# Will this change to a Trainium2 kernel pass its check?

The kernel runs 3 model parts in a row (wan, longf, mobilellm) on the 8 cores of one Trainium2 chip. It is written with Tile and Bass and kept as a source tree under src/, which a build step joins into one file. The check builds it, runs it in the instruction-level simulator with the race detector on, and compares the outputs with a reference. The source before the change passes.

## The change

~~~diff
--- a/src/common/attend.py
+++ b/src/common/attend.py
@@ -117,8 +117,6 @@
                 self.turn(n - 2)
             if 0 <= n - 3 <= last:
                 self.mix(n - 3)
-                if not self.wide:
-                    warm(self.kit, self.s, 3 + (n - 3) % 2, 1)
     def finish(self, *read):
         kit, s = self.kit, self.s
         s.finish(s.dve, kit.sb["att_stat"], kit.sb["diag"], *kit.ps, kit.sb["ident"], kit.sb["prob_t"])
--- a/src/mobilellm/project.py
+++ b/src/mobilellm/project.py
@@ -20,7 +20,7 @@
     nc, sb = kit.nc, kit.sb
     with section(kit, "mobilellm projections") as s:
         pe, dve, act = s.pe, s.dve, s.act
-        warm(kit, s, 7, 24)
+        warm(kit, s, 7, 30)
         pad(s, dve, sb["m_mix_all"])
         copied = []
         for f in range(6):
@@ -51,6 +51,7 @@
             if i >= 2:
                 turn(i - 2)
         turn(2)
+        warm(kit, s, 7, 3)
         n = pe.did(turn(3))
         for j, (name, lo, width) in enumerate(turns):
             line = act if j == 1 else dve
--- a/src/mobilellm/total.py
+++ b/src/mobilellm/total.py
@@ -1,10 +1,12 @@
 from src.common.base import ALU
 from src.common.lines import section
 from src.common.rows import OWN, cut, wide_block
+from src.common.warm import warm
 def run(kit):
     nc, sb = kit.nc, kit.sb
     with section(kit, "mobilellm total") as s:
         pe, dve = s.pe, s.dve
+        warm(kit, s, 6, 14)
         for c in range(3):
             p = kit.bank(c)[:, 0:384]
             for j in range(3):
@@ -18,7 +20,7 @@
             s.finish(pe, sb[f"m_part_all{c}"])
             s.finish(dve, sb[f"y2_{c}"])
         s.finish(dve, sb["m_x1"], kit.ps[0], kit.ps[1])
-        s.finish(pe, sb["ident"])
+        s.finish(pe, sb["ident"], sb["heat"], kit.ps[3])
 def store(engine, kit, c):
     out, every = kit.outs[2][:, cut(c)], kit.sb[f"y2_all{c}"]
     engine.dma_start(out=out[0:32, :], in_=every[48:80, 1, :])
~~~

## Review

The change drops a warm call in attend.py, raises one and adds one in project.py, adds one in total.py, and adds heat and kit.ps[3] to a finish there. Its new import places warm in src/common/warm.py. This look asks what warm does per matmul and whether it registers with the section.

~~~text
$ cat -n src/common/warm.py | sed -n '1,20p'
1	def warm(kit, s, bank, count):
2	    for _ in range(count):
3	        kit.nc.tensor.matmul(kit.bank(bank), lhsT=kit.sb["ident"][:], rhs=kit.sb["heat"][:], start=True, stop=True)
~~~

The import and the call on bank 6 are new in total.py. This look asks what the section waits for, and which tiles it finishes.

~~~text
$ cat -n src/mobilellm/total.py | sed -n '1,40p'
1	from src.common.base import ALU
2	from src.common.lines import section
3	from src.common.rows import OWN, cut, wide_block
4	def run(kit):
5	    nc, sb = kit.nc, kit.sb
6	    with section(kit, "mobilellm total") as s:
7	        pe, dve = s.pe, s.dve
8	        for c in range(3):
9	            p = kit.bank(c)[:, 0:384]
10	            for j in range(3):
11	                for r in range(8):
12	                    last = nc.tensor.matmul(
13	                        p[:, 128 * j:128 * j + 128], lhsT=wide_block(sb[f"m_part_all{c}"], (3 * r + j) * OWN), rhs=sb["ident"][:],
14	                        start=j == 0 and r == 0, stop=j == 2 and r == 7, skip_group_check=True,
15	                    )
16	            dve.after(pe, pe.did(last))
17	            dve.did(nc.vector.tensor_tensor(out=sb[f"y2_{c}"][:], in0=p[0:OWN, :], in1=sb["m_x1"][:, cut(c)], op=ALU.add))
18	            s.finish(pe, sb[f"m_part_all{c}"])
19	            s.finish(dve, sb[f"y2_{c}"])
20	        s.finish(dve, sb["m_x1"], kit.ps[0], kit.ps[1])
21	        s.finish(pe, sb["ident"])
22	def store(engine, kit, c):
23	    out, every = kit.outs[2][:, cut(c)], kit.sb[f"y2_all{c}"]
24	    engine.dma_start(out=out[0:32, :], in_=every[48:80, 1, :])
25	    engine.dma_start(out=out[32:512, :].rearrange("(r u) d -> u r d", u=OWN), in_=every[:, 2:8, :])
~~~

The import lines of total.py in the change name src/common/lines.py as the home of section. This look asks how a section orders engines and what finish does with a tile and an engine.

~~~text
$ cat -n src/common/lines.py | sed -n '1,80p'
1	from contextlib import contextmanager
2	class Line:
3	    def __init__(self, engine, sem):
4	        self.engine, self.sem, self.n = engine, sem, 0
5	    def did(self, inst, by=1):
6	        inst.then_inc(self.sem, by)
7	        self.n += by
8	        return self.n
9	    def after(self, line, n=None):
10	        self.engine.wait_ge(line.sem, line.n if n is None else n)
11	class Section:
12	    def __init__(self, kit):
13	        nc, sem = kit.nc, kit.sems
14	        self.kit, self.done, self.loaded, self.read, self.groups = kit, {}, {}, {}, {}
15	        self.pe, self.dve, self.act = Line(nc.tensor, sem["pe"]), Line(nc.vector, sem["dve"]), Line(nc.scalar, sem["act"])
16	        self.pool, self.sp = Line(nc.gpsimd, sem["pool"]), Line(nc.sync, sem["sp"])
17	    def finish(self, line, *tensors, n=None):
18	        self.done.setdefault((line.sem, line.n if n is None else n), []).extend(t[:] for t in tensors)
19	    def load(self, group, tensor, parts, engine=None):
20	        engine = engine or self.kit.nc.sync
21	        sem = self.kit.sems[group]
22	        entry = self.groups.setdefault(group, [sem, 0, []])
23	        for dst, src in parts:
24	            engine.dma_start(out=dst, in_=src).then_inc(sem, 16)
25	            entry[1] += 16
26	        entry[2].append(tensor)
27	    def weights(self, name, line=None):
28	        stream = self.kit.stream
29	        slot = stream.slot(name)
30	        if slot in self.loaded:
31	            (line or self.pe).engine.wait_ge(stream.sems[slot], self.loaded[slot])
32	        return stream.get(name)
33	    def drop(self, name, line=None, n=None, hold=False):
34	        stream, line = self.kit.stream, line or self.pe
35	        self.read[stream.slot(name)] = (line, line.n if n is None else n)
36	        stream.release(name)
37	        if not hold:
38	            self.refill()
39	    def refill(self, line=None, n=None, upto=None):
40	        stream = self.kit.stream
41	        if line:
42	            self.sp.after(line, n)
43	        while (slot := stream.free(upto)) is not None:
44	            if slot in self.read:
45	                self.sp.after(*self.read[slot])
46	            self.loaded[slot] = stream.issue(self.loaded.get(slot, 0))
47	    def prefetch(self, count):
48	        stream = self.kit.stream
49	        for _ in range(count):
50	            slot = stream.free(None)
51	            self.loaded[slot] = stream.issue()
52	    def keep(self, *names):
53	        stream = self.kit.stream
54	        for name in names:
55	            self.read[stream.slot(name)] = (self.pe, self.pe.n)
56	    def close(self):
57	        stream = self.kit.stream
58	        for slot, (line, n) in self.read.items():
59	            if slot not in self.loaded:
60	                self.finish(line, stream.slots[slot], n=n)
61	        for line in (self.pe, self.dve, self.act, self.pool, self.sp):
62	            if line.n:
63	                self.done.setdefault((line.sem, line.n), [])
64	        for sem, n, tensors in self.groups.values():
65	            self.done.setdefault((sem, n), []).extend(t[:] for t in tensors)
66	        for slot, n in self.loaded.items():
67	            self.done.setdefault((stream.sems[slot], n), []).append(stream.slots[slot][:])
68	@contextmanager
69	def section(kit, name):
70	    s = Section(kit)
71	    with kit.tc.tile_critical(name=name, done=s.done):
72	        yield s
73	        s.close()
~~~

warm.py line 3 issues a bare matmul with no increment, and lines.py line 18 stores finish tensors under a semaphore count. This look asks how mix, run and finish in attend.py treat the banks and heat around the removed warm.

~~~text
$ cat -n src/common/attend.py | sed -n '80,140p'
80	                line.after(pe, self.mixed[n - 3])
81	            line.after(pe, ends[hi])
82	            copy = line.engine.activation(out[:, lo:hi], t[:, lo:hi], ACT.Copy) if line is act else line.engine.tensor_copy(out[:, lo:hi], t[:, lo:hi])
83	            self.emptied[n].append((line, line.did(copy)))
84	    def mix(self, n):
85	        pe, u = self.s.pe, self.units[n]
86	        bank = self.out_bank(n)
87	        if bank in self.freed:
88	            pe.after(self.s.dve, self.freed[bank])
89	        for line, count in self.emptied[n]:
90	            pe.after(line, count)
91	        blocks = len(u.values)
92	        for b, v in enumerate(u.values):
93	            rhs = self.kit.sb["prob_t"][:, n % 3, b * 128:(b + 1) * 128]
94	            last = pe.engine.matmul(u.out, lhsT=v, rhs=rhs, start=b == 0, stop=b == blocks - 1)
95	        self.mixed[n] = pe.did(last)
96	        if u.store:
97	            self.s.dve.after(pe, self.mixed[n])
98	            self.freed[bank] = u.store(self.s.dve)
99	    def run(self):
100	        last = len(self.units) - 1
101	        self.s.act.engine.preload_act_table_set(EXP_SET)
102	        for n in range(last + 4):
103	            for m in ([n] if self.wide else [0, 1] if n == 0 else [n + 1]):
104	                if m <= last:
105	                    self.scores(m)
106	            if n == 0:
107	                self.s.refill(self.s.pe, self.scored[0], self.upto)
108	            if n < len(self.heat):
109	                warm(self.kit, self.s, *self.heat[n])
110	            if 0 <= n - 1 <= last:
111	                self.exp(n - 1)
112	            if 0 <= n - 2 <= last:
113	                self.diagonal(n - 2)
114	            if n <= last:
115	                self.top(n)
116	            if 0 <= n - 2 <= last:
117	                self.turn(n - 2)
118	            if 0 <= n - 3 <= last:
119	                self.mix(n - 3)
120	                if not self.wide:
121	                    warm(self.kit, self.s, 3 + (n - 3) % 2, 1)
122	    def finish(self, *read):
123	        kit, s = self.kit, self.s
124	        s.finish(s.dve, kit.sb["att_stat"], kit.sb["diag"], *kit.ps, kit.sb["ident"], kit.sb["prob_t"])
125	        s.finish(s.act, kit.sb["prob"], kit.sb["prob_t"], *kit.ps)
126	        s.finish(s.pe, kit.sb["prob"], kit.sb["ident"], kit.sb["prob_t"], kit.sb["heat"], *read)
~~~

The total.py lines show one section with three output chunks and no earlier mention of ps[3]. This look asks where the joined program names total, project and the neighbouring sections.

~~~text
$ grep -rnE 'total|project|\.run\(|attention|output|rows\.' src
src/main.py:7:    schedule.run(tc, ins, outs)
src/wan/cross.py:77:    with section(kit, "wan cross attention") as s:
src/wan/output.py:9:    with section(kit, "wan output") as s:
src/wan/cross_output.py:12:        with section(kit, "wan cross output") as s:
src/wan/mod.py:23:    nc, parts = kit.nc, rows.shape[1]
src/wan/attention.py:23:        with section(kit, "wan attention") as s:
src/wan/attention.py:25:            pipe.run()
src/wan/memkv.py:5:def project(kit, s, name, psum):
src/wan/memkv.py:27:    project(kit, s, "ck", psum)
src/wan/memkv.py:36:    project(kit, s, "cv", psum)
src/wan/qkv.py:8:def project(kit, s, name, i, psum):
src/wan/qkv.py:45:        project(kit, s, name, i, p)
src/wan/qkv.py:75:            s.act.after(s.pe, project(kit, s, "v", i, p))
src/mobilellm/output.py:12:        with section(kit, "mobilellm output") as s:
src/mobilellm/total.py:6:    with section(kit, "mobilellm total") as s:
src/mobilellm/project.py:21:    with section(kit, "mobilellm projections") as s:
src/mobilellm/rows.py:10:def output(kit):
src/mobilellm/rows.py:14:        with section(kit, "mobilellm output") as s:
src/mobilellm/rows.py:100:def total(kit):
src/mobilellm/rows.py:102:    with section(kit, "mobilellm total") as s:
src/mobilellm/enter.py:20:def fold_attention(kit):
src/mobilellm/attention.py:21:def project(kit):
src/mobilellm/attention.py:23:    with section(kit, "mobilellm projections") as s:
src/mobilellm/attention.py:86:        with section(kit, "mobilellm attention") as s:
src/mobilellm/attention.py:89:            pipe.run()
src/mobilellm/weights.py:12:    def output(r):
src/mobilellm/weights.py:24:    out += [Load(f"m_o{r}", (2, D), output(r)) for r in range(6)]
src/mobilellm/attend.py:23:        with section(kit, "mobilellm attention") as s:
src/mobilellm/attend.py:26:            pipe.run()
src/schedule.py:8:from src.longf import attend as l_attend, down as l_down, enter as l_enter, output as l_output, plan as l_plan, project as l_project, up as l_up
src/schedule.py:10:from src.mobilellm import attend as m_attend, down as m_down, enter as m_enter, output as m_output, plan as m_plan, project as m_project
src/schedule.py:11:from src.mobilellm import total as m_total, up as m_up, weights as m_weights
src/schedule.py:12:from src.wan import attention as w_attention, bias as w_bias, cross, cross_output, down, mod, norm, output, plan as w_plan, qkv, query, up
src/schedule.py:43:    norm.run(kit)
src/schedule.py:53:    w_attention.run(kit)
src/schedule.py:54:    output.run(kit)
src/schedule.py:55:    query.run(kit)
src/schedule.py:56:    cross.run(kit)
src/schedule.py:57:    cross_output.run(kit)
src/schedule.py:60:    up.run(kit)
(66 lines in all)
~~~

lines.py line 71 opens tile_critical with a done dictionary. This look asks which pages in docs/ describe the critical section, done and its waits.

~~~text
$ grep -rnE 'tile_critical|done=' docs
(library or docs, not printed)
~~~

total.py line 1 imports from src/common/base.py. This look asks which halves of which ps tensors banks 3, 4, 5, 6 and 7 stand for.

~~~text
$ cat -n src/common/base.py | sed -n '1,40p'
1	from concourse import bass, mybir
2	BF, F32, U8 = mybir.dt.bfloat16, mybir.dt.float32, mybir.dt.uint8
3	ALU, ACT, AX = mybir.AluOpType, mybir.ActivationFunctionType, mybir.AxisListType
4	PE, DVE, SCALAR, POOL, SP = (
5	    mybir.EngineType.PE, mybir.EngineType.DVE, mybir.EngineType.Activation, mybir.EngineType.Pool, mybir.EngineType.SP,
6	)
7	CORES = 8
8	GROUPS = [list(range(CORES))]
9	EXP_SET = "natural_log_exp_and_others"
10	SIZE = {BF: 2, F32: 4, U8: 1}
11	def nbytes(shape, dtype):
12	    n = SIZE[dtype]
13	    for d in shape[1:]:
14	        n *= d
15	    return n
16	class Kit:
17	    def __init__(self, tc, ins, outs):
18	        self.tc, self.nc, self.ins, self.outs = tc, tc.nc, ins, outs
19	        self.sb, self.stream, self.turn, self.collected = None, None, 0, 0
20	    def bank(self, b):
21	        return self.ps[b // 2][:, (b % 2) * 512:(b % 2) * 512 + 512]
22	    def pair(self, p):
23	        return self.ps[p][:, :]
24	    def bank16(self, b):
25	        return self.bank(b).bitcast(BF)
26	def ds(start, size):
27	    return bass.ds(start, size)
~~~

base.py puts banks 6 and 7 in ps[3]; the docs grep pointed to 02-tile.md lines 118 to 160. This look asks the entry rule of done and the rule for tensors it leaves out.

~~~text
$ cat -n docs/trainium-docs/programming-models/02-tile.md | sed -n '116,172p'
(library or docs, not printed)
~~~

schedule.py line 10 imports down from src.mobilellm as m_down. This look asks which banks m_down uses, which engines read them last, and what its finish lists.

~~~text
$ cat -n src/mobilellm/down.py | sed -n '1,45p'
1	from src.common.base import ACT
2	from src.common.exchange import scatter
3	from src.common.lines import section
4	from src.common.rows import OWN, pad
5	from src.mobilellm import config as C
6	def run(kit):
7	    nc, sb = kit.nc, kit.sb
8	    dst = [sb[f"m_part_all{j}"][:, 0:24 * OWN].rearrange("p (r f) -> p r f", r=8) for j in range(3)]
9	    with scatter(kit, [(dst[j], sb[f"m_part{j}"][:].rearrange("p s m u -> p s (m u)")) for j in range(3)], "R p S f -> S p R f"):
10	        with section(kit, "mobilellm down") as s:
11	            pe, dve, act = s.pe, s.dve, s.act
12	            zeroed = {j: s.pool.did(nc.gpsimd.memset(sb[f"m_part{j}"][:, 0:2, :, :], 0.0)) for j in range(3)}
13	            for j in range(3):
14	                pad(s, s.pool, sb[f"m_part_all{j}"])
15	            w = [s.weights(f"m_down{i}") for i in range(2)]
16	            freed = {}
17	            for m in range(C.KT):
18	                p = kit.bank(4 + m % 4)
19	                if m >= 4:
20	                    pe.after(*freed[m - 4])
21	                for k in range(3):
22	                    last = nc.tensor.matmul(p, lhsT=w[k // 2][:, k % 2, 128 * m:128 * m + 128], rhs=sb["m_hid"][:, k, :], start=k == 0, stop=k == 2)
23	                line, out = (act, dve)[m % 2], sb[f"m_part{m // 3}"][:, :, m % 3, :]
24	                line.after(pe, pe.did(last))
25	                line.after(s.pool, zeroed[m // 3])
26	                for dst, src in ((out[:, 1, 48:80], p[:, 0:32]), (out[:, 2:8, :], p[:, 32:512].rearrange("p (r u) -> p r u", u=OWN))):
27	                    freed[m] = (line, line.did(nc.scalar.activation(dst, src, ACT.Copy) if line is act else nc.vector.tensor_copy(dst, src)))
28	                s.finish(line, sb[f"m_part{m // 3}"], n=freed[m][1])
29	            for j in range(3):
30	                s.finish(s.pool, sb[f"m_part{j}"], n=zeroed[j])
31	            s.drop("m_down0")
32	            s.drop("m_down1")
33	            s.finish(act, kit.ps[2], kit.ps[3])
34	            s.finish(dve, kit.ps[2], kit.ps[3])
35	            s.finish(pe, sb["m_hid"])
~~~

schedule.py line 8 imports attend from src.longf as l_attend. This look asks whether its units, banks and finish need the dropped warm.

~~~text
$ cat -n src/longf/attend.py | sed -n '1,45p'
1	from src.common.attend import Attend, Unit
2	from src.common.exchange import scatter
3	from src.common.lines import section
4	from src.common.rows import OWN
5	from src.longf import config as C
6	def unit(kit, s, n):
7	    sb, (i, h) = kit.sb, divmod(n, 2)
8	    lo, hi = max(0, i - 1), min(C.TILES - 1, i + 1)
9	    part, tile = slice(64 * h, 64 * h + 64), slice(128 * i, 128 * i + 128)
10	    o = kit.bank(5 + i % 2)
11	    masks = [(0, "upper")] * (i > 0) + [(hi - lo, "lower")] * (i < C.TILES - 1)
12	    def store(dve):
13	        return dve.did(dve.engine.tensor_copy(sb["l_mix"][:, tile], o[:, 0:128]))
14	    return Unit(
15	        q=sb["l_q"][part, tile], keys=[sb["l_k"][part, 128 * lo:128 * hi + 128]], values=[sb["l_v"][:, b, part] for b in range(lo, hi + 1)],
16	        out=o[part, 0:128], store=store if h else None, masks=masks,
17	    )
18	def run(kit):
19	    sb = kit.sb
20	    with scatter(kit, [(sb["l_mix_all"][:, 0:8 * OWN].rearrange("p (r u) -> p r u", u=OWN), sb["l_mix"][:])], "R p (S u) -> S p R u"):
21	        with section(kit, "longf attention") as s:
22	            pipe = Attend(kit, s, [unit(kit, s, n) for n in range(2 * C.TILES)], False, lambda n: 5 + n // 2 % 2, [(7, 3)] * 2)
23	            pipe.run()
24	            pipe.finish(sb["l_q"], sb["l_k"], sb["l_v"], sb["upper"], sb["lower"])
25	            s.finish(s.dve, sb["l_mix"])
~~~

02-tile.md lines 118 to 172 make PE wait for ps[3] readers of m_down and leave matmuls of two row tiles in one bank to the kernel. In longf/attend.py the last two mix calls share a bank and lose the warm between them. Where do docs/ rule on row and column tiles in one bank?

~~~text
$ grep -rnE 'row tile|column tile|col tile|row-tile|tile_position|same PSUM bank|one PSUM bank' docs
(library or docs, not printed)
~~~

The grep pointed to 01-tensor-engine.md lines 431 to 433 and 02-psum.md line 127; line 433 has two row tiles collide if both write the same bank and quadrant and no order is set between them. In longf/attend.py the two last mix calls write partitions 0 to 63 and 64 to 127. What exactly does 02-psum.md require of them?

~~~text
$ cat -n docs/trainium-docs/memories/02-psum.md | sed -n '118,197p'
(library or docs, not printed)
~~~

02-psum.md lines 124 to 187 confine the bits that start=True clears to its own bank and let TensorE writes of different column tiles, on disjoint partitions, share a bank. Does the changed kernel pass?

## Verdict

1. The change drops the narrow warm in Attend, adds warms on bank 7 in project.py and 14 on bank 6 in total.py, and lists heat and ps[3] there.
2. Bank 6 in total: base.py line 21 puts it in ps[3], and down.py lines 33 and 34 list ps[3] for act and dve after their copies. With done, Tile makes the first warm wait for them. total.py reads banks 0 to 2, and the pe count that covers ps[3] comes after the warms.
3. Project: base.py line 21 puts bank 7 in ps[3]. The new warm precedes turn(3). No count changes, since warm increments nothing.
4. Attend: the dropped matmul had no increment. mix(n) waits for emptied[n]. Heat is still read through line 109.
5. The weightiest risk is the longf pair of last mixes, now adjacent in one bank. They write partitions 0 to 63 and 64 to 127, which are column tiles, and 02-psum.md allows that.
6. Open: the scheduler's choice of order, likely harmless. The kernel passes.

Forecast: passes.

## The check

~~~text
tile_stack_wan_longf_mobilellm.py: 49 modules, 2091 lines
Relative error of output 0 in the simulator: 2.557e-03
Relative error of output 1 in the simulator: 4.776e-03
Relative error of output 2 in the simulator: 6.052e-03
1 passed
~~~

## What the pass rests on

The check passed with relative errors of at most 6.052e-03, so the open points of build and scheduling did no harm. The likeliest prop is the finish on ps[3] in down.py lines 33 and 34. Which library lines name RaceCondition, and do they say how order is judged?

~~~text
$ grep -rnE 'RaceCondition|happens.before|vector clock' lib/concourse
(library or docs, not printed)
~~~

down.py line 23 gives m 6 to act and m 7 to dve, and line 33 lists ps[3] for act. Which lines of src/mobilellm/down.py state a wait or a finish that could order the act copies of bank 6 before the end of dve?

~~~text
$ grep -rnE 'after\(|finish\(|drop\(' src/mobilellm/down.py
20:                    pe.after(*freed[m - 4])
24:                line.after(pe, pe.did(last))
25:                line.after(s.pool, zeroed[m // 3])
28:                s.finish(line, sb[f"m_part{m // 3}"], n=freed[m][1])
30:                s.finish(s.pool, sb[f"m_part{j}"], n=zeroed[j])
31:            s.drop("m_down0")
32:            s.drop("m_down1")
33:            s.finish(act, kit.ps[2], kit.ps[3])
34:            s.finish(dve, kit.ps[2], kit.ps[3])
35:            s.finish(pe, sb["m_hid"])
~~~

The grep in down.py shows no line by which dve waits for act: line 20 ties PE to m minus 4, line 24 ties copies to PE. race_detector.pyi lines 41 to 44 name RaceCondition and PsumBankConflict; they did not show how order is judged. What does the check say when ps[3] leaves act's finish list?

In down.py, line 33 lists ps[3] under the act count. This gives the first warm of total.py, which overwrites bank 6 in ps[3], a wait for the two act copies that read bank 6 at m = 6. With ps[3] left under dve alone, Tile should wait only for the dve count, whose last copies read bank 7 at m = 7. Nothing read in down.py orders the act copies before those, so PE may overwrite bank 6 while act reads it. The race detector should report it.

~~~diff
--- a/src/mobilellm/down.py
+++ b/src/mobilellm/down.py
@@ -30,7 +30,7 @@
                 s.finish(s.pool, sb[f"m_part{j}"], n=zeroed[j])
             s.drop("m_down0")
             s.drop("m_down1")
-            s.finish(act, kit.ps[2], kit.ps[3])
+            s.finish(act, kit.ps[2])
             s.finish(dve, kit.ps[2], kit.ps[3])
             s.finish(pe, sb["m_hid"])
 
~~~

The build should succeed and the run should stop with a RaceCondition, likely its PsumBankConflict kind, between the act copy out of bank 6 of ps3 in down.py line 27 and the PE matmul of warm.py line 3.

~~~text
tile_stack_wan_longf_mobilellm.py: 49 modules, 2091 lines
Relative error of output 0 in the simulator: 2.557e-03
Relative error of output 1 in the simulator: 4.776e-03
Relative error of output 2 in the simulator: 6.052e-03
1 passed
~~~

The run without ps[3] in act's list still passed, so that listing was not needed here; the output does not show what ordered bank 6. In project.py the new warm stands behind turn(2), which waits for ends[2] only. Does the check fail if this warm writes bank 1, read by rotate at i = 3, instead of bank 7?

Bank 7 keeps the warm ahead of turn(3) away from every bank that project.py still reads. In project.py, line 39 puts i = 3 in bank 1, and act line 48 and dve lines 10 and 14 read it. turn(2) waits for ends[2], which covers the dve reads of i = 2 but not those of i = 3; the wait for ends[3] comes in turn(3), after the warm. On bank 1, PE overwrites products that dve is still to read, with no wait between, so the race detector should stop the run.

~~~diff
--- a/src/mobilellm/project.py
+++ b/src/mobilellm/project.py
@@ -51,7 +51,7 @@
             if i >= 2:
                 turn(i - 2)
         turn(2)
-        warm(kit, s, 7, 3)
+        warm(kit, s, 1, 3)
         n = pe.did(turn(3))
         for j, (name, lo, width) in enumerate(turns):
             line = act if j == 1 else dve
~~~

The build should succeed and the run should stop with a RaceCondition, possibly its PsumBankConflict kind, on bank 1 of ps0 between the PE matmul of warm.py line 3 and a dve read in rotate, project.py line 10 or 14.

~~~text
tile_stack_wan_longf_mobilellm.py: 49 modules, 2091 lines
E   concourse.bass_interp.WorkerRaceCondition: Worker process crashed during simulation: 1 (exit code 1), 2 (exit code 1), 3 (exit code 1), 4 (exit code 1), 5 (exit code 1), 6 (exit code 1), 7 (exit code 1), 8 (exit code 1)
E   Worker 1 raised bass_rust.PsumBankConflict: PSUM bank conflict (core 0): PE WRITE(ps0) and the earlier DVE READ(ps0) both use PSUM bank 1, partitions 0-31, and nothing orders them: the earlier instruction is DVE instruction #355 and engine PE is only synchronized with DVE instructions through #354. Two engines may not access one 2048-byte PSUM bank within the same 32-partition quadrant at the same time, reads included and whether or not their bytes overlap (here partitions 0-127 on DVE and 0-127 on PE): the bank is one single-ported RAM per partition and the hardware does not arbitrate. On trn2 the NEFF runs to completion and NRT reports TRAINIUM_NC_ERROR_TYPE_PSUM_COLLISION (NRT_EXEC_COMPLETED_WITH_ERR, code 1004), a colliding read can return corrupted data and a colliding Activation or DVE write is mostly dropped; measured for every pairing of a PE write, an Activation read or write and a DVE read or write in one block, clean across quadrants and across banks. Order the two with a semaphore wait, or put them on different banks. (neuron-cc's scheduler fences such pairs, in a pas
E   Prior Instruction I-6025 : DVE TensorTensor wait:S[act]>=185 out=[dt.bfloat16@timed_kernel/m_ra_254_set+256:[[512, 128], [1, 256]]] in=[dt.float32@ps0_set+512:[[1024, 128], [1, 256]], dt.bfloat16@timed_kernel/m_cos2_212_set+192:[[256, 128], [0, 4], [1, 64]]] op=AluOpType.mult  update:S[dve]++1 layer=timed_kernel
E   Current Instruction I-6039 :  PE Matmult out=[dt.float32@ps0_set+512:[[1024, 128], [1, 512]]] in=[dt.bfloat16@timed_kernel/heat_136_set:[[512, 128], [1, 512]], dt.bfloat16@timed_kernel/ident_138_set:[[128, 128], [1, 128]]] start_tensor_calc=True stop_tensor_calc=True tile_size=(128, 128) tile_position=(0, 0)  layer=timed_kernel
E   Prior READ AP: PhysicalAccessPattern(ap=[[1024, 128], [1, 256]], offset=512, dtype=dt.float32, dynamic_ap_info=None, memref='ps0', memsetref='ps0_set', shape_register=None, bass_ap=None)
E   Current WRITE AP: PhysicalAccessPattern(ap=[[1024, 128], [1, 512]], offset=512, dtype=dt.float32, dynamic_ap_info=None, memref='ps0', memsetref='ps0_set', shape_register=None, bass_ap=None)
E   Prior Instruction Traceback:
E     File "test_sim_stack_wan_longf_mobilellm.py", line 1161, in test_tile_stack_wan_longf_mobilellm
E       _rtest()
E     File "test_sim_stack_wan_longf_mobilellm.py", line 867, in test_tile_stack_wan_longf_mobilellm
E       _ret = tile_stack_wan_longf_mobilellm_kernel(tc, ins, outs)
E     File "src/main.py:7, in tile_stack_wan_longf_mobilellm_kernel
E       schedule__run(tc, ins, outs)
E     File "src/schedule.py:119, in schedule__run
E       schedule__mobilellm_layer(kit)
E     File "src/schedule.py:88, in schedule__mobilellm_layer
E       mobilellm_project__run(kit)
E     File "src/mobilellm/project.py:50, in mobilellm_project__run
E       ends.append(mobilellm_project__rotate(kit, s, i, p, free))
E     File "src/mobilellm/project.py:10, in mobilellm_project__rotate
E       dve.did(nc.vector.tensor_tensor(out=a, in0=x, in1=sb["m_cos2"][:, i, :].unsqueeze(1).to_broadcast([128, 4, 64]), op=common_base__ALU.mult))
E   Current Instruction Traceback:
E     File "test_sim_stack_wan_longf_mobilellm.py", line 1161, in test_tile_stack_wan_longf_mobilellm
E       _rtest()
E     File "test_sim_stack_wan_longf_mobilellm.py", line 867, in test_tile_stack_wan_longf_mobilellm
E       _ret = tile_stack_wan_longf_mobilellm_kernel(tc, ins, outs)
E     File "src/main.py:7, in tile_stack_wan_longf_mobilellm_kernel
E       schedule__run(tc, ins, outs)
E     File "src/schedule.py:119, in schedule__run
E       schedule__mobilellm_layer(kit)
E     File "src/schedule.py:88, in schedule__mobilellm_layer
E       mobilellm_project__run(kit)
E     File "src/mobilellm/project.py:54, in mobilellm_project__run
E       common_warm__warm(kit, s, 1, 3)
E     File "src/common/warm.py:3, in common_warm__warm
E       kit.nc.tensor.matmul(kit.bank(bank), lhsT=kit.sb["ident"][:], rhs=kit.sb["heat"][:], start=True, stop=True)
E   (The other workers' errors are in this exception's `raised`, and on stderr.)
1 failed
~~~

## Why

In project.py the new warm before turn(3) writes bank 7, the upper half of ps[3] by base.py line 21, and the check passed. The matmul in warm.py line 3 carries no increment, and in the failed run it carried no wait. Moved to bank 1, the same warm failed with PsumBankConflict: PE was synchronized with DVE only through #354, and nothing ordered it after #355, rotate's read at project.py line 10. That run isolates this warm's bank; the changes in attend.py and total.py were not isolated.

The first try took the act listing of ps[3] in down.py for an order that bank 6 needed; without it the check still passed, and the output does not show what ordered bank 6.

In these runs, mobilellm projection warms held on bank 7, and one failed on bank 1, where a DVE read was still unordered.

Read before the verdict: src/common/warm.py:1-20, src/mobilellm/total.py:1-40, src/common/lines.py:1-80, src/common/attend.py:80-140, src/common/base.py:1-40, docs/trainium-docs/programming-models/02-tile.md:116-172, src/mobilellm/down.py:1-45, src/longf/attend.py:1-45, docs/trainium-docs/memories/02-psum.md:118-197.
